# Will this change to a Trainium2 kernel pass its check?

The kernel runs 3 model parts in a row (gte, moonl, ernie) on the 8 cores of one Trainium2 chip. It is written with Tile and Bass and kept as a source tree under src/, which a build step joins into one file. The check builds it, runs it in the instruction-level simulator with the race detector on, and compares the outputs with a reference. The source before the change passes.

## The change

~~~diff
--- a/src/common/exchange.py
+++ b/src/common/exchange.py
@@ -1,12 +1,11 @@
 ALL = [list(range(8))]
-def send(tc, pieces, out):
-    with tc.collective(replica_groups=ALL, shared_outs=[out], sems=1) as cc:
-        total = 0
-        for dst, src, form, pattern in pieces:
-            total += cc.remote_dma_broadcast_einops(dst, src, remote_sem=cc.sems[0], **{form: pattern})
-        cc.wait_inc(cc.sems[0], total, acquire=[out])
-def gather(tc, out, mine):
-    send(tc, [(out, mine, "repeat", "R p f -> S p R f")], out)
-def scatter(tc, out, mine):
-    send(tc, [(out, mine, "rearrange", "R p S f -> S p R f")], out)
+def opened(tc, landing, sems):
+    return tc.collective(replica_groups=ALL, shared_outs=landing, sems=sems)
+def send(cc, sem, out, mine, form, pattern):
+    n = cc.remote_dma_broadcast_einops(out, mine, remote_sem=cc.sems[sem], **{form: pattern})
+    cc.wait_inc(cc.sems[sem], n, acquire=[out])
+def gather(cc, sem, out, mine):
+    send(cc, sem, out, mine, "repeat", "R p f -> S p R f")
+def scatter(cc, sem, out, mine):
+    send(cc, sem, out, mine, "rearrange", "R p S f -> S p R f")
 
--- a/src/schedule.py
+++ b/src/schedule.py
@@ -25,8 +25,12 @@
 def run(tc, ins, outs):
     nc = tc.nc
     a, s = Arena(nc), sems.alloc(tc)
-    c, g = consts.place(a), gte_plan.place(a)
-    y0_dram = nc.dram_tensor("y0_gathered", [8, 80, 768], BF)
+    c, g, m, e = consts.place(a), gte_plan.place(a), moonl_plan.place(a), ernie_plan.place(a)
+    y0_dram, y1_dram = nc.dram_tensor("y0_gathered", [8, 80, 768], BF), nc.dram_tensor("y1_gathered", [8, 64, 1024], BF)
+    landing = [t[:] for t in (*g.mix, g.x1_all, g.y_all, y0_dram, m.h_all, m.lk_all, m.mix, m.h2_all, m.y_all, y1_dram, e.x_all, e.z_all, e.y_all)]
+    with tc.manual_schedule(), exchange.opened(tc, landing, 14) as cc:
+        program(tc, nc, ins, outs, cc, a, s, c, g, m, e, y0_dram, y1_dram)
+def program(tc, nc, ins, outs, cc, a, s, c, g, m, e, y0_dram, y1_dram):
     pid = nc.sync.partition_id()
     gte_rows.run(tc, nc, c, g, a, s, ins, nc.vector.partition_id())
     consts.build(nc, c)
@@ -34,59 +38,56 @@
     gte_mix.load_weights(nc, g, ins)
     gte_ffn.load_weights(nc, g, ins)
     gte_project.run(tc, nc, c, g, a, s)
+    moonl_load.load_weights(nc, m, ins)
+    moonl_load.load_ffn_weights(nc, m, ins)
+    ernie_load.load_angles(nc, e, ins)
     consts.vector_columns(nc, c, a.bank_bf(7))
     gte_attend.run(nc, c, g, a)
-    exchange.send(tc, [(g.mix[i][:], g.mix_send[i][:], "rearrange", "R p S i -> S p R i") for i in range(1)], g.mix[0][:])
-    exchange.send(tc, [(g.mix[1][:], g.mix_send[1][:], "rearrange", "R p S i -> S p R i")], g.mix[1][:])
+    for i in range(2):
+        exchange.scatter(cc, i, g.mix[i][:], g.mix_send[i][:])
     gte_mix.run(nc, c, g, a)
-    exchange.gather(tc, g.x1_all[:], g.x1[:].rearrange("p m r -> p (m r)"))
+    exchange.gather(cc, 2, g.x1_all[:], g.x1[:].rearrange("p m r -> p (m r)"))
+    moonl_load.load_mix_weights(nc, m, ins)
+    moonl_load.load_angles(nc, m, ins, pid)
     gte_ffn.run(nc, g, a)
-    exchange.scatter(tc, g.y_all[:], g.y_send[:])
-    gte_finish.run(nc, c, g, a)
-    gte_finish.rows(nc, c, g, a)
-    exchange.send(tc, [(y0_dram[:], g.y0_rows[:], "repeat", "R p f -> S R p f")], y0_dram[:])
-    gte_finish.store(nc, y0_dram, outs[0])
-    m = moonl_plan.place(a)
-    y1_dram = nc.dram_tensor("y1_gathered", [8, 64, 1024], BF)
-    moonl_load.load_angles(nc, m, ins, pid)
-    moonl_load.load_weights(nc, m, ins)
-    moonl_load.load_mix_weights(nc, m, ins)
-    moonl_load.load_ffn_weights(nc, m, ins)
+    exchange.scatter(cc, 3, g.y_all[:], g.y_send[:])
     moonl_load.pack(nc, m)
     moonl_load.spread_angles(nc, m)
     moonl_load.turn_angles(nc, c, m, a)
     nc.gpsimd.memset(m.lk[:], 0.0)
+    gte_finish.run(nc, c, g, a)
     moonl_enter.normed(nc, c, m, a, g.y0)
-    exchange.gather(tc, m.h_all[:], m.h[:].rearrange("p k i -> p (k i)"))
+    exchange.gather(cc, 4, m.h_all[:], m.h[:].rearrange("p k i -> p (k i)"))
     moonl_enter.latents(nc, c, m, a)
-    exchange.send(tc, [(m.lk_all[:].rearrange("p k (r i) -> p k r i", r=8), m.lk[:], "repeat", "R p k i -> S p k R i")], m.lk_all[:])
+    exchange.send(cc, 5, m.lk_all[:].rearrange("p k (r i) -> p k r i", r=8), m.lk[:], "repeat", "R p k i -> S p k R i")
+    gte_finish.rows(nc, c, g, a)
+    exchange.send(cc, 6, y0_dram[:], g.y0_rows[:], "repeat", "R p f -> S R p f")
+    ernie_load.load_weights(nc, e, ins)
+    ernie_load.load_ffn_weights(nc, e, ins)
     moonl_project.run(nc, m, a)
     moonl_attend.run(nc, c, m, a)
-    exchange.scatter(tc, m.mix[:], m.mix_send[:])
-    moonl_mix.run(nc, c, m, a, g.y0)
-    exchange.gather(tc, m.h2_all[:], m.h2[:].rearrange("p k i -> p (k i)"))
-    moonl_ffn.run(nc, m, a)
-    exchange.scatter(tc, m.y_all[:], m.y_send[:])
-    moonl_finish.run(nc, c, m, a)
-    moonl_finish.rows(nc, c, m, a)
-    exchange.send(tc, [(y1_dram[:], m.y1_rows[:], "repeat", "R p f -> S R p f")], y1_dram[:])
-    nc.sync.dma_start(out=outs[1][:].rearrange("(r p) f -> r p f", r=8), in_=y1_dram[:])
-    e = ernie_plan.place(a)
-    ernie_load.load_angles(nc, e, ins)
-    ernie_load.load_weights(nc, e, ins)
-    ernie_load.load_ffn_weights(nc, e, ins)
+    exchange.scatter(cc, 7, m.mix[:], m.mix_send[:])
+    gte_finish.store(nc, y0_dram, outs[0])
     ernie_load.load_values(nc, e, ins)
     ernie_load.build_turn(nc, c, e, a.bank_bf(7))
+    moonl_mix.run(nc, c, m, a, g.y0)
+    exchange.gather(cc, 8, m.h2_all[:], m.h2[:].rearrange("p k i -> p (k i)"))
+    moonl_ffn.run(nc, m, a)
+    exchange.scatter(cc, 9, m.y_all[:], m.y_send[:])
     ernie_load.turn_keys(nc, c, e, a, ins)
+    moonl_finish.run(nc, c, m, a)
     ernie_enter.slices(nc, e, m.y1)
-    exchange.scatter(tc, e.x_all[:], e.x_send[:])
+    exchange.scatter(cc, 10, e.x_all[:], e.x_send[:])
+    moonl_finish.rows(nc, c, m, a)
     ernie_enter.normed(nc, c, e, a)
     ernie_enter.project(nc, c, e, a)
+    exchange.send(cc, 11, y1_dram[:], m.y1_rows[:], "repeat", "R p f -> S R p f")
     ernie_attend.run(nc, c, e, a)
     ernie_mix.part(nc, c, e, a)
-    exchange.gather(tc, e.z_all[:], e.z_part[:])
+    exchange.gather(cc, 12, e.z_all[:], e.z_part[:])
+    nc.sync.dma_start(out=outs[1][:].rearrange("(r p) f -> r p f", r=8), in_=y1_dram[:])
     ernie_mix.normed(nc, c, e, a)
     ernie_ffn.run(nc, e, a)
-    exchange.gather(tc, e.y_all[:], e.y_part[:])
+    exchange.gather(cc, 13, e.y_all[:], e.y_part[:])
     ernie_finish.run(nc, c, e, a, outs[2])
 
~~~

## Review

The diff moves moonl_plan.place and ernie_plan.place ahead of all work, opens one collective with 14 semaphores over 14 landing tensors, and wraps the program in tc.manual_schedule. Two loads for moonl, load_weights and load_ffn_weights, now precede gte_attend. Since schedule.py is one of the two changed files, what does its unchanged head show about the imports, the Arena and the semaphores?

~~~text
$ cat -n src/schedule.py | sed -n '1,60p'
1	from src.common import consts, exchange, sems
2	from src.common.arena import BF, Arena
3	from src.ernie import attend as ernie_attend
4	from src.ernie import enter as ernie_enter
5	from src.ernie import ffn as ernie_ffn
6	from src.ernie import finish as ernie_finish
7	from src.ernie import load as ernie_load
8	from src.ernie import mix as ernie_mix
9	from src.ernie import plan as ernie_plan
10	from src.gte import attend as gte_attend
11	from src.gte import ffn as gte_ffn
12	from src.gte import finish as gte_finish
13	from src.gte import mix as gte_mix
14	from src.gte import plan as gte_plan
15	from src.gte import project as gte_project
16	from src.gte import rows as gte_rows
17	from src.moonl import attend as moonl_attend
18	from src.moonl import enter as moonl_enter
19	from src.moonl import ffn as moonl_ffn
20	from src.moonl import finish as moonl_finish
21	from src.moonl import load as moonl_load
22	from src.moonl import mix as moonl_mix
23	from src.moonl import plan as moonl_plan
24	from src.moonl import project as moonl_project
25	def run(tc, ins, outs):
26	    nc = tc.nc
27	    a, s = Arena(nc), sems.alloc(tc)
28	    c, g = consts.place(a), gte_plan.place(a)
29	    y0_dram = nc.dram_tensor("y0_gathered", [8, 80, 768], BF)
30	    pid = nc.sync.partition_id()
31	    gte_rows.run(tc, nc, c, g, a, s, ins, nc.vector.partition_id())
32	    consts.build(nc, c)
33	    consts.load_vectors(nc, c, ins)
34	    gte_mix.load_weights(nc, g, ins)
35	    gte_ffn.load_weights(nc, g, ins)
36	    gte_project.run(tc, nc, c, g, a, s)
37	    consts.vector_columns(nc, c, a.bank_bf(7))
38	    gte_attend.run(nc, c, g, a)
39	    exchange.send(tc, [(g.mix[i][:], g.mix_send[i][:], "rearrange", "R p S i -> S p R i") for i in range(1)], g.mix[0][:])
40	    exchange.send(tc, [(g.mix[1][:], g.mix_send[1][:], "rearrange", "R p S i -> S p R i")], g.mix[1][:])
41	    gte_mix.run(nc, c, g, a)
42	    exchange.gather(tc, g.x1_all[:], g.x1[:].rearrange("p m r -> p (m r)"))
43	    gte_ffn.run(nc, g, a)
44	    exchange.scatter(tc, g.y_all[:], g.y_send[:])
45	    gte_finish.run(nc, c, g, a)
46	    gte_finish.rows(nc, c, g, a)
47	    exchange.send(tc, [(y0_dram[:], g.y0_rows[:], "repeat", "R p f -> S R p f")], y0_dram[:])
48	    gte_finish.store(nc, y0_dram, outs[0])
49	    m = moonl_plan.place(a)
50	    y1_dram = nc.dram_tensor("y1_gathered", [8, 64, 1024], BF)
51	    moonl_load.load_angles(nc, m, ins, pid)
52	    moonl_load.load_weights(nc, m, ins)
53	    moonl_load.load_mix_weights(nc, m, ins)
54	    moonl_load.load_ffn_weights(nc, m, ins)
55	    moonl_load.pack(nc, m)
56	    moonl_load.spread_angles(nc, m)
57	    moonl_load.turn_angles(nc, c, m, a)
58	    nc.gpsimd.memset(m.lk[:], 0.0)
59	    moonl_enter.normed(nc, c, m, a, g.y0)
60	    exchange.gather(tc, m.h_all[:], m.h[:].rearrange("p k i -> p (k i)"))
~~~

The head shows Arena from src/common/arena.py and sems.alloc from src/common/sems.py; lines 28 and 49 place gte first and moonl only after gte_finish.store at line 48. The change calls the same place functions together. Which lines of src/ place tiles or release them, and with what offsets?

~~~text
$ grep -rnE 'class Arena|def place|def (sbuf|bank|at|take|alloc)|offset|release|tile_pool|manual|priority|semaphore|wait_ge|then_inc' src
src/gte/project.py:9:            nc.tensor.wait_ge(s.dve[0], 4)
src/gte/project.py:14:            last.then_inc(s.pe[0], 1)
src/gte/project.py:17:            nc.tensor.wait_ge(s.dve[0], 8)
src/gte/project.py:21:        nc.tensor.matmul(out, p.one_row, p.bv[:], start=False, stop=True, skip_group_check=True).then_inc(s.pe[1], 1)
src/gte/project.py:30:        nc.vector.wait_ge(s.pool[0], max(0, 2 * g - 1))
src/gte/project.py:31:        nc.vector.wait_ge(s.pe[0], 3 * g + 1)
src/gte/project.py:32:        stt(p.t[0][:], plain, b[:, 0:1], cs[:, 0, cols], OP.add, OP.mult).then_inc(s.dve[0], 1)
src/gte/project.py:33:        nc.vector.wait_ge(s.pe[0], 3 * g + 2)
src/gte/project.py:34:        stt(p.t[1][:], swapped, b[:, 2:3], cs[:, 1, cols], OP.add, OP.mult).then_inc(s.dve[0], 1)
src/gte/project.py:35:        nc.vector.wait_ge(s.pool[0], 2 * g)
src/gte/project.py:36:        nc.vector.wait_ge(s.pe[0], 3 * g + 3)
src/gte/project.py:37:        stt(p.t[2][0:64, :], third[0:64], b[0:64, 1:2], cs[0:64, 0, cols], OP.add, OP.mult).then_inc(s.dve[0], 1)
src/gte/project.py:38:        stt(p.t[3][0:64, :], third[64:128], b[64:128, 1:2], cs[64:128, 1, cols], OP.add, OP.mult).then_inc(s.dve[0], 1)
src/gte/project.py:39:        nc.gpsimd.wait_ge(s.dve[0], 4 * g + 2)
src/gte/project.py:40:        nc.gpsimd.tensor_tensor(out[:, 0, cols], p.t[0][:], p.t[1][:], OP.add).then_inc(s.pool[0], 1)
src/gte/project.py:41:        nc.gpsimd.wait_ge(s.dve[0], 4 * g + 4)
src/gte/project.py:42:        nc.gpsimd.tensor_tensor(out[0:64, 1, cols], p.t[2][0:64, :], p.t[3][0:64, :], OP.add).then_inc(s.pool[0], 1)
src/gte/project.py:45:        nc.scalar.wait_ge(s.pe[1], j + n)
src/gte/project.py:47:        nc.scalar.copy(p.va[:, j : j + n, :, 0:64], src).then_inc(s.act[0], 1)
src/gte/project.py:52:        nc.gpsimd.memset(p.va[:, :, :, 64:128], 1.0).then_inc(s.pool[1], 1)
src/gte/rows.py:28:    nc.tensor.wait_ge(ready, 2)
src/gte/rows.py:30:        nc.tensor.wait_ge(*stream.there(s.load, t))
src/gte/rows.py:34:        last.then_inc(turned, 1)
src/gte/rows.py:37:            nc.scalar.wait_ge(turned, t + 1)
src/gte/rows.py:38:            nc.scalar.copy(out, src).then_inc(s.act[0], 1)
src/gte/rows.py:40:            nc.vector.wait_ge(turned, t + 1)
src/gte/rows.py:41:            nc.vector.tensor_copy(out, src).then_inc(s.dve[0], 1)
src/gte/rows.py:42:    nc.tensor.wait_ge(ready, 5)
src/gte/rows.py:47:        last.then_inc(turned, 1)
src/gte/rows.py:49:        nc.scalar.wait_ge(turned, 6 + i)
src/gte/rows.py:50:        nc.scalar.copy(out[:, 0, :, 64:80], bank[:, 0:128].rearrange("p (s i) -> p s i", i=16)).then_inc(s.act[0], 1)
src/gte/rows.py:51:        nc.scalar.copy(out[:, 0, :, 0:64], bank[:, 128:640].rearrange("p (s i) -> p s i", i=64)).then_inc(s.act[0], 1)
src/gte/rows.py:55:    nc.gpsimd.wait_ge(*stream.there(s.load, 5))
src/gte/rows.py:56:    nc.gpsimd.tensor_copy(flat, p.cs[:, 0].unsqueeze(2).broadcast_to([128, 5, 4, 32])).then_inc(s.pool[0], 1)
src/gte/rows.py:57:    nc.gpsimd.wait_ge(*stream.there(s.load, 6))
src/gte/rows.py:60:        nc.gpsimd.tensor_scalar(sin[:, :, :, side, :], src, sign, None, OP.mult).then_inc(s.pool[0], 1)
src/gte/rows.py:63:    nc.vector.wait_ge(*stream.there(s.load, BIAS + 1))
src/gte/rows.py:65:        nc.vector.wait_ge(*stream.there(s.load, i))
src/gte/rows.py:67:            copy.then_inc(packed, 1)
src/gte/rows.py:68:    nc.tensor.wait_ge(packed, 4)
(72 lines in all)
~~~

The grep was cut at 40 of 72 lines; they show hand-set semaphores in src/gte/project.py and src/gte/rows.py but not where tiles are placed. The first hazard is memory: moonl and ernie tiles now live beside gte tiles. From the import at schedule.py:14, what offsets does the gte plan give?

~~~text
$ cat -n src/gte/plan.py | sed -n '1,70p'
1	from types import SimpleNamespace
2	from src.common.arena import BF, F32
3	def place(a):
4	    p = SimpleNamespace()
5	    p.wq = a.at("w0", 0, "gte_wq", [128, 6, 384])
6	    p.wk = a.at("w0", 4608, "gte_wk", [128, 6, 384])
7	    p.wv = a.at("w0", 9216, "gte_wv", [128, 6, 192])
8	    p.wo_a = a.at("w0", 11520, "gte_wo_a", [128, 4, 768])
9	    p.wo_b = a.at("w0", 17664, "gte_wo_b", [64, 4, 768])
10	    p.gate = a.at("w0", 23808, "gte_gate", [128, 6, 384])
11	    p.up = a.at("w0", 28416, "gte_up", [128, 6, 384])
12	    p.down = a.at("w0", 33024, "gte_down", [128, 3, 768])
13	    p.rows = a.at("kv", 0, "gte_rows", [128, 5, 768])
14	    p.cs = a.at("kv", 7680, "gte_cs", [128, 2, 5, 32])
15	    p.cs4 = a.at("kv", 8320, "gte_cs4", [128, 2, 5, 128])
16	    p.xt = a.at("kv", 10880, "gte_xt", [128, 6, 640])
17	    p.xq = a.at("kv", 18560, "gte_xq", [128, 6, 320])
18	    p.cst = a.at("kv", 22400, "gte_cst", [128, 2, 640])
19	    p.csq = a.at("kv", 24960, "gte_csq", [128, 2, 320])
20	    p.qt = a.at("kv", 26240, "gte_qt", [128, 2, 320])
21	    p.kt = a.at("kv", 27520, "gte_kt", [128, 2, 640])
22	    p.va = a.at("kv", 30080, "gte_va", [128, 5, 3, 128])
23	    p.t = [a.at("kv", 33920 + 1280 * i, f"gte_t{i}", [128, 320], F32) for i in range(4)]
24	    p.brow = a.at("kv", 39040, "gte_brow", [1, 2, 384])
25	    p.bv = a.at("kv", 40576, "gte_bv", [1, 192])
26	    p.bcol = a.at("kv", 40960, "gte_bcol", [128, 6], F32)
27	    p.xown = a.at("kv", 40992, "gte_xown", [128, 6, 80])
28	    p.pt = [a.at("act", 3200 * i, f"gte_pt{i}", [128, 5, 320]) for i in range(3)]
29	    p.diag = [a.at("act", 17792 + 640 * i, f"gte_diag{i}", [128, 320]) for i in range(3)]
30	    p.negm = a.at("act", 19712, "gte_negm", [128, 16], F32)
31	    p.rec = a.at("act", 19776, "gte_rec", [64, 320], F32)
32	    p.mix_send = [a.at("act", 21056, "gte_mix_send0", [128, 8, 40]), a.at("act", 21696, "gte_mix_send1", [64, 8, 40])]
33	    p.mix = [a.at("rx", 27648, "gte_mix0", [128, 8, 40]), a.at("rx", 28288, "gte_mix1", [64, 8, 40])]
34	    p.zb = a.at("act", 22336, "gte_zb", [128, 6, 80])
35	    p.c = a.at("act", 23296, "gte_c", [128, 6, 80], F32)
36	    p.sq = a.at("act", 25216, "gte_sq", [128, 6, 80])
37	    p.r = a.at("act", 26176, "gte_r", [128, 80], F32)
38	    p.n = a.at("act", 26496, "gte_n", [128, 6, 80], F32)
39	    p.x1 = a.at("act", 28416, "gte_x1", [128, 6, 80])
40	    p.y0 = a.at("act", 29376, "gte_y0", [128, 6, 80])
41	    p.y0_rows = a.at("act", 30336, "gte_y0_rows", [80, 768])
42	    p.x1_all = a.at("rx", 0, "gte_x1_all", [128, 8, 480])
43	    p.act = [a.at("act", 31872 + 1280 * i, f"gte_act{i}", [128, 320], F32) for i in range(2)]
44	    p.hid = a.at("act", 34432, "gte_hid", [128, 3, 640])
45	    p.y_send = a.at("act", 0, "gte_y_send", [128, 8, 480])
46	    p.y_all = a.at("rx", 8192, "gte_y_all", [128, 8, 480])
47	    return p
~~~

schedule.py:23 imports the moonl plan, and its place is called before any gte work in the change. Which offsets does the moonl plan give, and does it share bytes with gte tiles by construction?

~~~text
$ cat -n src/moonl/plan.py | sed -n '1,60p'
1	from types import SimpleNamespace
2	from src.common.arena import BF, F32
3	def place(a):
4	    p = SimpleNamespace()
5	    p.wq = a.at("w1", 0, "moonl_wq", [128, 8, 192])
6	    p.wq4 = a.at("w1", 3072, "moonl_wq4", [128, 8, 256])
7	    p.wkv = a.at("w1", 7168, "moonl_wkv", [128, 8, 320])
8	    p.lift = a.at("w1", 12288, "moonl_lift", [128, 2, 256])
9	    p.lift4 = a.at("w1", 13312, "moonl_lift4", [128, 2, 256])
10	    p.gate = a.at("w1", 16384, "moonl_gate", [128, 8, 352])
11	    p.up = a.at("w1", 22016, "moonl_up", [128, 8, 352])
12	    p.down = a.at("w1", 27648, "moonl_down", [128, 3, 1024])
13	    p.wo = a.at("w0", 0, "moonl_wo", [128, 8, 1024])
14	    p.cs = a.at("act", 35840, "moonl_cs", [128, 2, 4, 16])
15	    p.cs8 = a.at("act", 36096, "moonl_cs8", [128, 2, 4, 128])
16	    p.cos = a.at("act", 38144, "moonl_cos", [128, 512])
17	    p.sin = a.at("act", 39168, "moonl_sin", [128, 512])
18	    p.own_cs = a.at("act", 40192, "moonl_own_cs", [64, 2, 16])
19	    p.own_cs4 = a.at("act", 40256, "moonl_own_cs4", [64, 2, 64])
20	    p.own_cos = a.at("act", 40512, "moonl_own_cos", [64, 64])
21	    p.own_sin = a.at("act", 40640, "moonl_own_sin", [64, 64])
22	    p.sq = a.at("act", 22336, "moonl_sq", [128, 8, 64])
23	    p.r = a.at("act", 23360, "moonl_r", [128, 64], F32)
24	    p.h = a.at("act", 23616, "moonl_h", [128, 8, 64])
25	    p.lk = a.at("act", 24640, "moonl_lk", [128, 3, 64])
26	    p.kt_own = [a.at("act", 25024 + 256 * i, f"moonl_kt_own{i}", [32, 64], F32) for i in range(2)]
27	    p.h_all = a.at("rx", 16384, "moonl_h_all", [128, 8, 512])
28	    p.lk_all = a.at("rx", 24576, "moonl_lk_all", [128, 3, 512])
29	    p.qt = [a.at("act", 1024 * h, f"moonl_qt{h}", [96, 512]) for h in range(2)]
30	    p.kt = [a.at("act", 2048 + 1024 * h, f"moonl_kt{h}", [96, 512]) for h in range(2)]
31	    p.t = [a.at("act", 4096 + 2048 * i, f"moonl_t{i}", [64, 512], F32) for i in range(2)]
32	    p.va = a.at("act", 8192, "moonl_va", [128, 4, 2, 128])
33	    p.pt = [a.at("act", 10240 + 2560 * h, f"moonl_pt{h}", [128, 1280]) for h in range(2)]
34	    p.diag = [a.at("act", 15360 + 1024 * h, f"moonl_diag{h}", [128, 512]) for h in range(2)]
35	    p.negm = a.at("act", 17408, "moonl_negm", [128, 8], F32)
36	    p.rec = a.at("act", 17440, "moonl_rec", [64, 512], F32)
37	    p.mix_send = a.at("act", 19488, "moonl_mix_send", [128, 8, 64])
38	    p.mix = a.at("rx", 27648, "moonl_mix", [128, 8, 64])
39	    p.z = a.at("act", 25536, "moonl_z", [128, 8, 64], F32)
40	    p.h2 = a.at("act", 27584, "moonl_h2", [128, 8, 64])
41	    p.h2_all = a.at("rx", 0, "moonl_h2_all", [128, 8, 512])
42	    p.act = [a.at("act", 28608 + 2048 * i, f"moonl_act{i}", [128, 512], F32) for i in range(2)]
43	    p.hid = a.at("act", 32704, "moonl_hid", [128, 3, 512])
44	    p.y_send = a.at("act", 0, "moonl_y_send", [128, 8, 512])
45	    p.y_all = a.at("rx", 8192, "moonl_y_all", [128, 8, 512])
46	    p.y1 = a.at("act", 20512, "moonl_y1", [128, 8, 64])
47	    p.y1_rows = a.at("act", 40768, "moonl_y1_rows", [64, 1024])
48	    return p
~~~

The plans show shared bytes: moonl_cs (act 35840, 256 bytes) lies inside gte_hid (act 34432, 3 x 640 x 2 = 3840 bytes, to 38272); moonl_wo (w0 0 to 16384) covers gte_wq, wk, wv and part of gte_wo_a. From the hunk that puts load_angles and load_mix_weights before gte_ffn.run: which tiles do these loads write, on which queues?

~~~text
$ cat -n src/moonl/load.py | sed -n '1,60p'
1	from concourse import bass, mybir
2	OP = mybir.AluOpType
3	def load_angles(nc, p, ins, pid):
4	    for i, name in enumerate(("moonl_cos", "moonl_sin")):
5	        nc.sync.dma_start(out=p.cs[:, i], in_=ins[name][:].rearrange("(t p) e -> p t e", p=128))
6	        nc.sync.dma_start(out=p.own_cs[:, i, :], in_=ins[name][bass.ds(pid * 64, 64), :])
7	def load_weights(nc, p, ins):
8	    by_rows = lambda name: ins[name][:].rearrange("(c p) n -> p c n", p=128)
9	    nc.sync.dma_start(out=p.wkv[:, :, 0:288], in_=by_rows("moonl_w_kv"))
10	    nc.sync.dma_start(out=p.wq[:], in_=by_rows("moonl_w_q"))
11	    nc.sync.dma_start(out=p.lift[:], in_=by_rows("moonl_w_lift"))
12	def load_ffn_weights(nc, p, ins):
13	    for w, name in ((p.gate, "gate"), (p.up, "up")):
14	        nc.sync.dma_start(out=w[:], in_=ins["moonl_w_" + name][:].rearrange("(c p) n -> p c n", p=128))
15	    down = ins["moonl_w_down"]
16	    nc.sync.dma_start(out=p.down[:, 0:2, :], in_=down[0:256, :].rearrange("(c p) n -> p c n", p=128))
17	    nc.sync.dma_start(out=p.down[0:96, 2, :], in_=down[256:352, :])
18	def load_mix_weights(nc, p, ins):
19	    nc.sync.dma_start(out=p.wo[:], in_=ins["moonl_w_o"][:].rearrange("(c p) n -> p c n", p=128))
20	def pack(nc, p):
21	    q = p.wq[:].rearrange("p c (h e) -> p c h e", h=2)
22	    nc.gpsimd.tensor_copy(p.wq4[:, :, 0:128].rearrange("p c (h e) -> p c h e", h=2), q[:, :, :, 0:64])
23	    nc.gpsimd.tensor_copy(p.wq4[:, :, 128:192].rearrange("p c (h e) -> p c h e", h=2), q[:, :, :, 64:96])
24	    for side in range(2):
25	        out = p.wq4[:, :, 192:256].rearrange("p c (h s e) -> p c h s e", h=2, s=2)[:, :, :, side, :]
26	        nc.gpsimd.tensor_copy(out, q[:, :, :, 80 - 16 * side : 96 - 16 * side])
27	        nc.gpsimd.tensor_copy(p.wkv[:, :, 288 + 16 * side : 304 + 16 * side], p.wkv[:, :, 272 - 16 * side : 288 - 16 * side])
28	    lift = p.lift[:].rearrange("p c (h s e) -> p c h s e", h=2, s=2)
29	    for s in range(2):
30	        nc.gpsimd.tensor_copy(p.lift4[:, :, 128 * s : 128 * s + 128].rearrange("p c (h e) -> p c h e", h=2), lift[:, :, :, s, :])
31	def spread_angles(nc, p):
32	    for cs, out, n in ((p.cs, p.cs8, 8), (p.own_cs, p.own_cs4, 4)):
33	        q = out[:].rearrange("p i t (q e) -> p i t q e", q=n) if n == 8 else out[:].rearrange("p i (q e) -> p i q e", q=n)
34	        for k in range(n):
35	            nc.gpsimd.tensor_copy(q[:, 0, ..., k, :], cs[:, 0])
36	            nc.gpsimd.tensor_scalar(q[:, 1, ..., k, :], cs[:, 1], (-1.0, 1.0)[k % 2], None, OP.mult)
37	def turn_angles(nc, c, p, a):
38	    for i, (out, own) in enumerate(((p.cos, p.own_cos), (p.sin, p.own_sin))):
39	        bank = a.bank_bf(6 + i)
40	        for t in range(4):
41	            nc.tensor.transpose(bank[:, 128 * t : 128 * t + 128], p.cs8[:, i, t, :], c.ident[:])
42	        nc.tensor.transpose(bank[0:64, 512:576], p.own_cs4[:, i, :], c.ident[0:64, 0:64])
43	        nc.vector.tensor_copy(out[:], bank[:, 0:512])
44	        nc.vector.tensor_copy(own[:], bank[0:64, 512:576])
~~~

The other side of the shared bytes is the gte feed-forward step, imported at schedule.py:11 and run after load_angles in the change. Which tiles does it write and read, on which engines, and does it write all of gte_hid?

~~~text
$ cat -n src/gte/ffn.py | sed -n '1,40p'
1	from concourse import mybir
2	OP, ACT = mybir.AluOpType, mybir.ActivationFunctionType
3	def load_weights(nc, p, ins):
4	    nc.sync.dma_start(out=p.gate[:], in_=ins["gte_w_gate"][:].rearrange("(c p) n -> p c n", p=128))
5	    nc.sync.dma_start(out=p.up[:], in_=ins["gte_w_up"][:].rearrange("(c p) n -> p c n", p=128))
6	    nc.sync.dma_start(out=p.down[:], in_=ins["gte_w_down"][:].rearrange("(c p) n -> p c n", p=128))
7	def run(nc, p, a):
8	    x = p.x1_all[:].rearrange("p r (k i) -> p r k i", k=6)
9	    for f in range(3):
10	        for n in range(2):
11	            gate, up = a.bank(2 * (n % 2))[:, 0:320], a.bank(2 * (n % 2) + 1)[:, 0:320]
12	            for out, w in ((gate, p.gate), (up, p.up)):
13	                for k in range(6):
14	                    nc.tensor.matmul(out, w[:, k, 128 * f : 128 * f + 128], x[:, 4 * n : 4 * n + 4, k, :], start=k == 0, stop=k == 5)
15	            nc.scalar.activation(p.act[n][:], gate, ACT.Gelu_apprx_tanh)
16	            nc.vector.tensor_tensor(p.hid[:, f, 320 * n : 320 * n + 320], p.act[n][:], up, OP.mult)
17	    y = p.y_send[:].rearrange("p s (m i) -> p s m i", m=6)
18	    for m in range(6):
19	        for n in range(2):
20	            out = a.bank(4 + (2 * m + n) % 4)[:, 0:320]
21	            for f in range(3):
22	                nc.tensor.matmul(out, p.down[:, f, 128 * m : 128 * m + 128], p.hid[:, f, 320 * n : 320 * n + 320], start=f == 0, stop=f == 2)
23	            to, src = y[:, 4 * n : 4 * n + 4, m, :], out.rearrange("p (s i) -> p s i", s=4)
24	            if n:
25	                nc.scalar.copy(to, src)
26	            else:
27	                nc.vector.tensor_copy(to, src)
~~~

The plans call a.at(region, offset, name, shape) and schedule.py:2 imports Arena from src/common/arena.py. The outcome of two tensors on one range of bytes depends on it. How does at turn an offset into a tensor, and does it check, track or forbid overlap?

~~~text
$ cat -n src/common/arena.py | sed -n '1,50p'
1	from concourse import mybir
2	BF, F32 = mybir.dt.bfloat16, mybir.dt.float32
3	REGIONS = {
4	    "const": (0, 4096),
5	    "w0": (4096, 38912),
6	    "w1": (43008, 33792),
7	    "w2": (76800, 18432),
8	    "kv": (95232, 42240),
9	    "rx": (137472, 28928),
10	    "act": (166400, 45312),
11	}
12	SIZE = 211712
13	class Arena:
14	    def __init__(self, nc):
15	        slab = nc.alloc_sbuf_tensor("arena", [128, SIZE], mybir.dt.uint8)
16	        self.nc, self.base = nc, nc.lookup_mloc(slab).addr
17	        self.pair = [nc.alloc_psum_tensor(f"pair{i}", [128, 1024], F32) for i in range(4)]
18	    def at(self, region, offset, name, shape, dtype=BF):
19	        start, size = REGIONS[region]
20	        bytes_ = mybir.dt.size(dtype)
21	        for n in shape[1:]:
22	            bytes_ *= n
23	        assert offset % 32 == 0 and offset + bytes_ <= size, (region, name, offset, bytes_)
24	        return self.nc.alloc_sbuf_tensor_at(name, shape, dtype, offset=self.base + start + offset)
25	    def bank(self, i):
26	        return self.pair[i // 2][:, 512 * (i % 2) : 512 * (i % 2) + 512]
27	    def bank_bf(self, i):
28	        return self.bank(i).bitcast(BF)
~~~

moonl/load.py:5 writes p.cs on nc.sync; gte/ffn.py:16 writes hid on nc.vector, where f=1, n=0 covers act 35712 to 36352, all of moonl_cs (35840 to 36096), before spread_angles (load.py:35-36) reads it. Arena.at checks region bounds, not overlap. Which library lines define alloc_sbuf_tensor_at, manual_schedule, and reads of bytes of another tensor?

~~~text
$ grep -rnE 'def (alloc_sbuf_tensor_at|manual_schedule|collective)\b|shared_outs|stale|another tensor|uninit|unwritten|overwritten|[Oo]wner(ship)? of (the )?(byte|mem)' lib/concourse
(library or docs, not printed)
~~~

The diff also runs ernie_load.load_angles before gte_attend and ernie loads before moonl_project; schedule.py:9 imports the ernie plan. Which regions hold the early-written ernie tiles, and which gte or moonl tiles lie on those bytes?

~~~text
$ cat -n src/ernie/plan.py | sed -n '1,60p'
1	from types import SimpleNamespace
2	from src.common.arena import BF, F32
3	def place(a):
4	    p = SimpleNamespace()
5	    p.wq = a.at("w0", 16384, "ernie_wq", [128, 8, 1024])
6	    p.wk = a.at("w0", 32768, "ernie_wk", [128, 8, 128])
7	    p.wv = a.at("w0", 34816, "ernie_wv", [128, 8, 128])
8	    p.wo = a.at("w1", 0, "ernie_wo", [128, 8, 1024])
9	    p.gate = a.at("w2", 0, "ernie_gate", [128, 8, 384])
10	    p.up = a.at("w2", 6144, "ernie_up", [128, 8, 384])
11	    p.down = a.at("w2", 12288, "ernie_down", [128, 3, 1024])
12	    p.v = a.at("kv", 0, "ernie_v", [128, 6, 11, 128])
13	    p.kt = a.at("kv", 16896, "ernie_kt", [128, 6, 1408])
14	    p.k = [a.at("kv", 33792 + 2816 * i, f"ernie_k{i}", [128, 11, 128]) for i in range(3)]
15	    p.x_send = a.at("act", 8192, "ernie_x_send", [128, 8, 48])
16	    p.x_all = a.at("rx", 16384, "ernie_x_all", [128, 8, 48])
17	    p.sq = a.at("act", 8960, "ernie_sq", [128, 8, 24])
18	    p.r = a.at("act", 9344, "ernie_r", [128, 24], F32)
19	    p.h = a.at("act", 9440, "ernie_h", [128, 8, 6])
20	    p.qk = a.at("act", 9536, "ernie_qk", [128, 54])
21	    p.qkr = a.at("act", 9664, "ernie_qkr", [128, 54])
22	    p.vn = a.at("act", 9792, "ernie_vn", [128, 6], F32)
23	    p.top = a.at("act", 9824, "ernie_top", [128, 48])
24	    p.negm = a.at("act", 9920, "ernie_negm", [48, 1], F32)
25	    p.diag = a.at("act", 9952, "ernie_diag", [48, 48])
26	    p.pt = a.at("act", 10048, "ernie_pt", [128, 6, 11, 8])
27	    p.pn = a.at("act", 11104, "ernie_pn", [128, 48], F32)
28	    p.tot = a.at("act", 11296, "ernie_tot", [128, 48], F32)
29	    p.o = a.at("act", 11488, "ernie_o", [128, 48], F32)
30	    p.mix = a.at("act", 11680, "ernie_mix", [128, 48])
31	    p.z_part = a.at("act", 11776, "ernie_z_part", [128, 48], F32)
32	    p.z_all = a.at("rx", 17408, "ernie_z_all", [128, 8, 48], F32)
33	    p.z = a.at("act", 11968, "ernie_z", [128, 8, 24], F32)
34	    p.h2 = a.at("act", 12736, "ernie_h2", [128, 8, 24])
35	    p.act = a.at("act", 13120, "ernie_act", [128, 72], F32)
36	    p.hid = a.at("act", 13408, "ernie_hid", [128, 3, 24])
37	    p.y_part = a.at("act", 13568, "ernie_y_part", [128, 192], F32)
38	    p.y_all = a.at("rx", 19456, "ernie_y_all", [128, 8, 192], F32)
39	    p.y = a.at("act", 14336, "ernie_y", [128, 192], F32)
40	    p.y2 = a.at("act", 15104, "ernie_y2", [128, 8, 24])
41	    p.y2_rows = a.at("act", 42816, "ernie_y2_rows", [24, 1024])
42	    p.cs = a.at("const", 2720, "ernie_cs", [2, 64])
43	    p.cs2 = a.at("const", 2848, "ernie_cs2", [2, 128])
44	    p.cols = a.at("const", 3104, "ernie_cols", [128, 2], F32)
45	    p.turn_a = a.at("const", 3136, "ernie_turn_a", [128, 128])
46	    return p
~~~

The ernie plan puts ernie_wo at w1 0 to 16384, over moonl_wq, wq4, wkv and the lifts, and moonl_lk (act 24640) lies in gte_c (23296 to 25216). The library grep was cut and showed a check_uninitialized_reads switch in timeline_sim.py, no rule. Do the library lines say whether a tensor read over another tensor's newer bytes is reported or merely returns them?

~~~text
$ grep -rnE 'check_uninitialized_reads.*(if|when|report)|clobber|other tensor|different (tensor|tile|owner)|bytes of another|now belong|overlapping (tensor|alloc|address|memory)|last (written|writer)|def alloc_sbuf_tensor_at|alias(es|ed|ing) (tensor|mem|sbuf|address)' lib/concourse
(library or docs, not printed)
~~~

The diff places ernie_load.load_weights before moonl_project.run and ernie_wo shares w1 with moonl weights. Which ernie function loads wo, and on what queue?

~~~text
$ cat -n src/ernie/load.py | sed -n '1,50p'
1	from concourse import mybir
2	OP = mybir.AluOpType
3	def load_angles(nc, p, ins):
4	    nc.sync.dma_start(out=p.cs[0:1, :], in_=ins["ernie_cos"][:])
5	    nc.sync.dma_start(out=p.cs[1:2, :], in_=ins["ernie_sin"][:])
6	def build_turn(nc, c, p, bank_bf):
7	    pairs = p.cs2[:].rearrange("p (i two) -> p i two", two=2)
8	    for side in range(2):
9	        nc.gpsimd.tensor_copy(pairs[:, :, side], p.cs[:])
10	    nc.tensor.transpose(bank_bf[:, 0:2], p.cs2[:], c.ident[0:2, 0:2])
11	    nc.vector.tensor_copy(p.cols[:], bank_bf[:, 0:2])
12	    nc.gpsimd.tensor_scalar(p.turn_a[:], c.swap_signed[:], p.cols[:, 1:2], None, OP.mult)
13	    nc.gpsimd.tensor_scalar(c.turn[:], c.ident[:], p.cols[:, 0:1], None, OP.mult)
14	    nc.gpsimd.tensor_tensor(c.turn[:], c.turn[:], p.turn_a[:], OP.add)
15	def load_weights(nc, p, ins):
16	    for w, name in ((p.wq, "q"), (p.wk, "k"), (p.wv, "v"), (p.wo, "o")):
17	        nc.sync.dma_start(out=w[:], in_=ins["ernie_w_" + name][:].rearrange("(c p) n -> p c n", p=128))
18	def load_ffn_weights(nc, p, ins):
19	    for w, name in ((p.gate, "gate"), (p.up, "up"), (p.down, "down")):
20	        nc.sync.dma_start(out=w[:], in_=ins["ernie_w_" + name][:].rearrange("(c p) n -> p c n", p=128))
21	def load_values(nc, p, ins):
22	    for u in range(6):
23	        nc.sync.dma_start(out=p.v[:, u], in_=ins["ernie_v_past"][u, 0].rearrange("(p j) e -> p j e", p=128))
24	def turn_keys(nc, c, p, a, ins):
25	    for u in range(6):
26	        k = p.k[u % 3]
27	        nc.sync.dma_start(out=k[:], in_=ins["ernie_k_past"][u, 0].rearrange("(p j) e -> p j e", p=128))
28	        both = a.pair[u % 2][:].bitcast(p.k[0].dtype)
29	        for j in range(11):
30	            nc.tensor.transpose(both[:, 128 * j : 128 * j + 128], k[:, j, :], c.ident[:])
31	        if u % 2:
32	            nc.scalar.copy(p.kt[:, u, :], both[:, 0:1408])
33	        else:
34	            nc.vector.tensor_copy(p.kt[:, u, :], both[:, 0:1408])
~~~

load.py:15-17 of ernie loads wo on nc.sync; whether moonl_project reads those w1 bytes later stays unread, as does gte_finish and gte_c. bass_interp_rust.pyi:461-462 say of the interpreter's byte tracker that, with its check of uninitialized reads on (the default), a read raises if some other tensor was the last to write the bytes. Do docs/ lines say that Tile under manual_schedule orders accesses to overlapping addresses of different tensors?

~~~text
$ grep -rnE 'alloc_sbuf_tensor_at|manual_schedule|last written|overlapping|same (bytes|address)|by address|physical (bytes|address)|another tensor' docs
(library or docs, not printed)
~~~

02-tile.md:154, in its list for critical sections with done=, says that tensors which alloc_sbuf_tensor_at put on common bytes under differing names count as aliases, and that Tile orders accesses to them outside the body of such a section and at its edges. Line 184 says that manual_schedule without engines= holds every engine to the written order, while Tile adds the waits for data. Does the check report the read of moonl_cs at load.py:35 after gte/ffn.py:16 wrote gte_hid over it?

## Verdict

1. The change puts moonl_load.load_angles before gte_ffn.run, while spread_angles stays after it. Before, load_angles followed gte_finish.store (schedule.py:48, 51), so gte_hid was already written.
2. Placement: gte_hid is act 34432, 3 x 640 x 2 = 3840 bytes, to 38272 (gte/plan.py:44). moonl_cs is act 35840, 2 x 4 x 16 x 2 = 256 bytes, to 36096 (moonl/plan.py:14). arena.py:23-24 checks region bounds, not overlap.
3. load.py:5 fills moonl_cs on nc.sync. Then gte/ffn.py:16 on nc.vector, at f=1, n=0, writes 34432 + 1280 = 35712 to 36352, which covers moonl_cs. Then load.py:35-36 reads moonl_cs on nc.gpsimd, with no reload in between.
4. Race on these bytes: outside the body of a critical section and at its edges, Tile orders accesses to aliases, that is tensors which alloc_sbuf_tensor_at put on common bytes under differing names (02-tile.md:154), and adds data waits under manual_schedule (line 184). Ordering saves the sequence but not the angles.
5. bass_interp_rust.pyi:461 says a read of bytes last written through another tensor raises by default. This weighs most: bad read.
6. Open: ernie_wo (w1 0 to 16384) is loaded before moonl_project, over moonl_wq to lift4; the reads there were not opened. moonl_lk (act 24640) lies in gte_c, and its memset now precedes gte_finish, which was not opened. Both would likely be bad reads too.
7. Open: the semaphore counts of the single collective and its overlapping landing tensors (rx 0, 8192, 16384, 27648), and the new queue orders, were not followed into the library.

Forecast: bad read.

## The check

~~~text
tile_stack_gte_moonl_ernie.py: 34 modules, 1034 lines
E   concourse.bass_interp.WorkerFailure: Worker process crashed during simulation: 1 (exit code 1), 2 (exit code 1), 3 (exit code 1), 4 (exit code 1), 5 (exit code 1), 6 (exit code 1), 7 (exit code 1), 8 (exit code 1)
E   Worker 1 raised RuntimeError: Attempt to read data for sbuf tensor timed_kernel/moonl_cs_168 (id: 81) accessed memory that's potentially conflicting with
E     - timed_kernel/gte_hid_156 (debug: Some(OpDebugInfo(OpDebugInfoData { op_name: None, tensorizer_id: None, filename: Some("tile_stack_gte_moonl_ernie.py"), lineno: Some(27), bass_funcname: Some("common_arena__Arena.at"), kernel_name: Some("test_tile_stack_gte_moonl_ernie:timed_kernel"), 
E    [len(self.mem_ids) = 164]
E   caused by RuntimeError: in instruction I-924: OpDebugInfo(OpDebugInfoData { op_name: None, tensorizer_id: None, filename: Some("tile_stack_gte_moonl_ernie.py"), lineno: Some(822), bass_funcname: Some("moonl_load__spread_angles"), kernel_name: Some("test_tile_stack_gte_moonl_ernie:timed_kernel"), 
E   (The other workers' errors are in this exception's `raised`, and on stderr.)
1 failed
~~~

## Finding the cause

The check confirmed the bad read: spread_angles read moonl_cs under newer bytes of gte_hid. The trace left ernie_wo over the moonl weights and moonl_lk over gte_c open. Which lines of src/moonl read p.wq, wq4, wkv, lift, lift4 or wo, and which lines touch p.lk or the angle tiles?

~~~text
$ grep -rnE 'p\.(wq|wq4|wkv|lift|lift4|wo|gate|up|down|lk|cos|sin|own_cos|own_sin|kt_own|sq|r|h|qt|kt)\b' src/moonl
src/moonl/mix.py:12:            nc.tensor.matmul(z[:, m, :], p.wo[:, r, 128 * m : 128 * m + 128], p.mix[:, r, :], start=False, stop=r == 7)
src/moonl/mix.py:13:    nc.scalar.activation(p.sq[:], z, ACT.Square)
src/moonl/mix.py:15:    norm.rms_scale(nc, c, p.sq, range(8), c.eps_wide[:], a.bank(3)[:, 0:64], p.r[:])
src/moonl/mix.py:16:    norm.rms_apply(nc, p.z, consts.columns(c, "moonl_g_m"), p.r[:], p.h2, range(8))
src/moonl/project.py:8:            nc.tensor.matmul(out, p.wq4[:, k, 128 * m : 128 * m + 128], h[:, :, k, :], start=k == 0, stop=k == 7)
src/moonl/project.py:10:        nc.scalar.copy(p.qt[head][0:64, :], plain[64 * head : 64 * head + 64])
src/moonl/project.py:11:    nc.vector.tensor_tensor(p.t[0][:], turned[0:64], p.cos[0:64, :], OP.mult)
src/moonl/project.py:12:    nc.vector.tensor_tensor(p.t[1][:], turned[64:128], p.sin[64:128, :], OP.mult)
src/moonl/project.py:15:        nc.vector.tensor_tensor(p.qt[head][64:96, :], p.t[0][half, :], p.t[1][half, :], OP.add)
src/moonl/project.py:20:        nc.tensor.matmul(out, p.lift4[:, k, 0:128], lat[:, k, :], start=k == 0, stop=k == 1)
src/moonl/project.py:22:        nc.scalar.copy(p.kt[head][0:64, :], out[64 * head : 64 * head + 64])
src/moonl/project.py:23:        nc.vector.tensor_copy(p.kt[head][64:96, :], lat[0:32, 2, :])
src/moonl/project.py:28:            nc.tensor.matmul(bank[:, j, :], p.lk_all[:, k, 128 * j : 128 * j + 128], p.lift4[:, k, 128:256], start=k == 0, stop=k == 1)
src/moonl/plan.py:5:    p.wq = a.at("w1", 0, "moonl_wq", [128, 8, 192])
src/moonl/plan.py:6:    p.wq4 = a.at("w1", 3072, "moonl_wq4", [128, 8, 256])
src/moonl/plan.py:7:    p.wkv = a.at("w1", 7168, "moonl_wkv", [128, 8, 320])
src/moonl/plan.py:8:    p.lift = a.at("w1", 12288, "moonl_lift", [128, 2, 256])
src/moonl/plan.py:9:    p.lift4 = a.at("w1", 13312, "moonl_lift4", [128, 2, 256])
src/moonl/plan.py:10:    p.gate = a.at("w1", 16384, "moonl_gate", [128, 8, 352])
src/moonl/plan.py:11:    p.up = a.at("w1", 22016, "moonl_up", [128, 8, 352])
src/moonl/plan.py:12:    p.down = a.at("w1", 27648, "moonl_down", [128, 3, 1024])
src/moonl/plan.py:13:    p.wo = a.at("w0", 0, "moonl_wo", [128, 8, 1024])
src/moonl/plan.py:16:    p.cos = a.at("act", 38144, "moonl_cos", [128, 512])
src/moonl/plan.py:17:    p.sin = a.at("act", 39168, "moonl_sin", [128, 512])
src/moonl/plan.py:20:    p.own_cos = a.at("act", 40512, "moonl_own_cos", [64, 64])
src/moonl/plan.py:21:    p.own_sin = a.at("act", 40640, "moonl_own_sin", [64, 64])
src/moonl/plan.py:22:    p.sq = a.at("act", 22336, "moonl_sq", [128, 8, 64])
src/moonl/plan.py:23:    p.r = a.at("act", 23360, "moonl_r", [128, 64], F32)
src/moonl/plan.py:24:    p.h = a.at("act", 23616, "moonl_h", [128, 8, 64])
src/moonl/plan.py:25:    p.lk = a.at("act", 24640, "moonl_lk", [128, 3, 64])
src/moonl/plan.py:26:    p.kt_own = [a.at("act", 25024 + 256 * i, f"moonl_kt_own{i}", [32, 64], F32) for i in range(2)]
src/moonl/plan.py:29:    p.qt = [a.at("act", 1024 * h, f"moonl_qt{h}", [96, 512]) for h in range(2)]
src/moonl/plan.py:30:    p.kt = [a.at("act", 2048 + 1024 * h, f"moonl_kt{h}", [96, 512]) for h in range(2)]
src/moonl/enter.py:9:    nc.scalar.activation(p.sq[:, 0:6, :], x, ACT.Square)
src/moonl/enter.py:10:    norm.rms_scale(nc, c, p.sq, FOLD, c.eps_wide[:], a.bank(4)[:, 0:64], p.r[:])
src/moonl/enter.py:12:    norm.rms_apply(nc, x, gain, p.r[:], p.h, FOLD)
src/moonl/enter.py:17:            nc.tensor.matmul(down[0 : hi - lo, m, :], p.wkv[:, k, lo:hi], p.h[:, k, :], start=k == 0, stop=k == 7)
src/moonl/enter.py:18:    nc.scalar.activation(p.sq[:, 0:2, :], down[:, 0:2, :], ACT.Square)
src/moonl/enter.py:19:    norm.rms_scale(nc, c, p.sq, (0, 1), c.eps_latent[:], a.bank(4)[:, 0:64], p.r[:])
src/moonl/enter.py:20:    norm.rms_apply(nc, down, consts.columns(c, "moonl_g_c"), p.r[:], p.lk, (0, 1))
(62 lines in all)
~~~

The diff puts the memset of moonl_lk ahead of gte_finish.run, and moonl_lk at act 24640 lies inside gte_c. Does gte_finish write gte_c after that memset?

~~~text
$ cat -n src/gte/finish.py | sed -n '1,50p'
1	from src.common import consts, norm
2	from src.gte.mix import scratch
3	def run(nc, c, p, a):
4	    flat = a.bank(0)[:, 0:480]
5	    for r in range(8):
6	        nc.tensor.matmul(flat, c.ident[:], p.y_all[:, r, :], start=r == 0, stop=False)
7	    nc.tensor.matmul(flat, c.ident[:], p.x1[:].rearrange("p m r -> p (m r)"), start=False, stop=True)
8	    z = flat.rearrange("p (m r) -> p m r", m=6)
9	    stat = [a.bank(1)[:, 0:80], a.bank(2)[:, 0:80]]
10	    norm.layer_norm(nc, c, z, scratch(p), consts.columns(c, "gte_g_m"), consts.columns(c, "gte_b_m"), c.eps_gte[:], stat, p.y0[:])
11	def rows(nc, c, p, a):
12	    bank = a.bank_bf(3)
13	    for m in range(6):
14	        nc.tensor.transpose(bank[0:80, 128 * m : 128 * m + 128], p.y0[:, m, :], c.ident[:])
15	    nc.vector.tensor_copy(p.y0_rows[:], bank[0:80, 0:768])
16	def store(nc, gathered, out):
17	    nc.sync.dma_start(out=out[128:640, :].rearrange("(s i) d -> s i d", s=8), in_=gathered[:, 0:64, :])
18	    nc.sync.dma_start(out=out[0:128, :].rearrange("(s i) d -> s i d", s=8), in_=gathered[:, 64:80, :])
~~~

A cure that moves gte_hid within the act region needs the complete list of tiles there. Which lines of src/ touch hid, call a.at on rx, const or w2, or place raw tensors in another way?

~~~text
$ grep -rnE 'a\.at\("(rx|const|w2)|alloc_sbuf_tensor|alloc_psum_tensor|^from src.*arena|p\.hid\b|\.hid\[' src
src/gte/plan.py:2:from src.common.arena import BF, F32
src/gte/plan.py:33:    p.mix = [a.at("rx", 27648, "gte_mix0", [128, 8, 40]), a.at("rx", 28288, "gte_mix1", [64, 8, 40])]
src/gte/plan.py:42:    p.x1_all = a.at("rx", 0, "gte_x1_all", [128, 8, 480])
src/gte/plan.py:44:    p.hid = a.at("act", 34432, "gte_hid", [128, 3, 640])
src/gte/plan.py:46:    p.y_all = a.at("rx", 8192, "gte_y_all", [128, 8, 480])
src/gte/ffn.py:16:            nc.vector.tensor_tensor(p.hid[:, f, 320 * n : 320 * n + 320], p.act[n][:], up, OP.mult)
src/gte/ffn.py:22:                nc.tensor.matmul(out, p.down[:, f, 128 * m : 128 * m + 128], p.hid[:, f, 320 * n : 320 * n + 320], start=f == 0, stop=f == 2)
src/ernie/plan.py:2:from src.common.arena import BF, F32
src/ernie/plan.py:9:    p.gate = a.at("w2", 0, "ernie_gate", [128, 8, 384])
src/ernie/plan.py:10:    p.up = a.at("w2", 6144, "ernie_up", [128, 8, 384])
src/ernie/plan.py:11:    p.down = a.at("w2", 12288, "ernie_down", [128, 3, 1024])
src/ernie/plan.py:16:    p.x_all = a.at("rx", 16384, "ernie_x_all", [128, 8, 48])
src/ernie/plan.py:32:    p.z_all = a.at("rx", 17408, "ernie_z_all", [128, 8, 48], F32)
src/ernie/plan.py:36:    p.hid = a.at("act", 13408, "ernie_hid", [128, 3, 24])
src/ernie/plan.py:38:    p.y_all = a.at("rx", 19456, "ernie_y_all", [128, 8, 192], F32)
src/ernie/plan.py:42:    p.cs = a.at("const", 2720, "ernie_cs", [2, 64])
src/ernie/plan.py:43:    p.cs2 = a.at("const", 2848, "ernie_cs2", [2, 128])
src/ernie/plan.py:44:    p.cols = a.at("const", 3104, "ernie_cols", [128, 2], F32)
src/ernie/plan.py:45:    p.turn_a = a.at("const", 3136, "ernie_turn_a", [128, 128])
src/ernie/ffn.py:10:    nc.vector.tensor_tensor(p.hid[:].rearrange("p f i -> p (f i)"), p.act[:], up, OP.mult)
src/ernie/ffn.py:13:            nc.tensor.matmul(y[:, 24 * m : 24 * m + 24], p.down[:, f, 128 * m : 128 * m + 128], p.hid[:, f, :], start=f == 0, stop=f == 2)
src/moonl/plan.py:2:from src.common.arena import BF, F32
src/moonl/plan.py:27:    p.h_all = a.at("rx", 16384, "moonl_h_all", [128, 8, 512])
src/moonl/plan.py:28:    p.lk_all = a.at("rx", 24576, "moonl_lk_all", [128, 3, 512])
src/moonl/plan.py:38:    p.mix = a.at("rx", 27648, "moonl_mix", [128, 8, 64])
src/moonl/plan.py:41:    p.h2_all = a.at("rx", 0, "moonl_h2_all", [128, 8, 512])
src/moonl/plan.py:43:    p.hid = a.at("act", 32704, "moonl_hid", [128, 3, 512])
src/moonl/plan.py:45:    p.y_all = a.at("rx", 8192, "moonl_y_all", [128, 8, 512])
src/moonl/ffn.py:12:        nc.vector.tensor_tensor(p.hid[0:n, f, :], p.act[f % 2][0:n, :], up, OP.mult)
src/moonl/ffn.py:17:            nc.tensor.matmul(out, p.down[0:n, f, 128 * m : 128 * m + 128], p.hid[0:n, f, :], start=f == 0, stop=f == 2)
src/schedule.py:2:from src.common.arena import BF, Arena
src/common/arena.py:15:        slab = nc.alloc_sbuf_tensor("arena", [128, SIZE], mybir.dt.uint8)
src/common/arena.py:17:        self.pair = [nc.alloc_psum_tensor(f"pair{i}", [128, 1024], F32) for i in range(4)]
src/common/arena.py:24:        return self.nc.alloc_sbuf_tensor_at(name, shape, dtype, offset=self.base + start + offset)
src/common/consts.py:3:from src.common.arena import BF, F32
src/common/consts.py:13:        ident=a.at("const", 0, "ident", [128, 128]),
src/common/consts.py:14:        ones=a.at("const", 256, "ones", [128, 128]),
src/common/consts.py:15:        mask=a.at("const", 512, "mask", [128, 128]),
src/common/consts.py:16:        mask_t=a.at("const", 768, "mask_t", [128, 128]),
src/common/consts.py:17:        half=a.at("const", 1024, "half", [128, 128]),
(48 lines in all)
~~~

gte_finish.run writes through scratch(p) of gte/mix.py; moonl/project.py reads wq4 and lift4 after the ernie_wo load. The diff also loads ernie_cs (const 2720) ahead of vector_columns. Which const tiles does consts.place set, and does vector_columns read a staging tile over those bytes?

~~~text
$ cat -n src/common/consts.py | sed -n '1,70p'
1	from types import SimpleNamespace
2	from concourse import mybir
3	from src.common.arena import BF, F32
4	OP = mybir.AluOpType
5	NEG = -1e30
6	VECTORS = [
7	    ("gte_g_a", 6, 768**0.5), ("gte_g_m", 6, 768**0.5), ("gte_b_a", 6, 1.0), ("gte_b_m", 6, 1.0), ("moonl_g_c", 2, 16.0),
8	    ("moonl_g_a", 8, 32.0), ("moonl_g_m", 8, 32.0), ("ernie_g_a", 8, 32.0), ("ernie_g_m", 8, 32.0),
9	]
10	ROWS = 58
11	def place(a):
12	    return SimpleNamespace(
13	        ident=a.at("const", 0, "ident", [128, 128]),
14	        ones=a.at("const", 256, "ones", [128, 128]),
15	        mask=a.at("const", 512, "mask", [128, 128]),
16	        mask_t=a.at("const", 768, "mask_t", [128, 128]),
17	        half=a.at("const", 1024, "half", [128, 128]),
18	        swap_signed=a.at("const", 1280, "swap_signed", [128, 128]),
19	        turn=a.at("const", 1536, "turn", [128, 128]),
20	        rows=a.at("const", 1792, "vec_rows", [ROWS, 128]),
21	        cols=a.at("const", 2048, "vec_cols", [128, ROWS], F32),
22	        zeros=a.at("const", 2304, "zeros", [128, 128]),
23	        eps_gte=a.at("const", 2624, "eps_gte", [128, 1], F32),
24	        eps_wide=a.at("const", 2656, "eps_wide", [128, 1], F32),
25	        eps_latent=a.at("const", 2688, "eps_latent", [128, 1], F32),
26	    )
27	def load_vectors(nc, c, ins):
28	    row = 0
29	    for name, n, _ in VECTORS:
30	        nc.sync.dma_start(out=c.rows[row : row + n, :], in_=ins[name][:].rearrange("(c p) -> c p", p=128))
31	        row += n
32	def build(nc, c):
33	    nc.gpsimd.memset(c.zeros[:], 0.0)
34	    for t, value in ((c.eps_gte, 768 * 1e-5), (c.eps_wide, 1024 * 1e-6), (c.eps_latent, 256 * 1e-6)):
35	        nc.gpsimd.memset(t[:], value)
36	    pick = dict(pattern=[[-1, 128]], base=0, channel_multiplier=1)
37	    nc.gpsimd.affine_select(c.mask[:], c.zeros[:], compare_op=OP.is_ge, fill=NEG, **pick)
38	    nc.gpsimd.affine_select(c.mask_t[:], c.zeros[:], compare_op=OP.is_ge, fill=NEG, pattern=[[1, 128]], base=0, channel_multiplier=-1)
39	    nc.gpsimd.tensor_scalar(c.half[:], c.ident[:], 0.5, None, OP.mult)
40	    pairs, swapped = (t[:].rearrange("p (i two) -> p i two", two=2) for t in (c.ident, c.swap_signed))
41	    nc.gpsimd.tensor_scalar(swapped[:, :, 0], pairs[:, :, 1], -1.0, None, OP.mult)
42	    nc.gpsimd.tensor_copy(swapped[:, :, 1], pairs[:, :, 0])
43	def vector_columns(nc, c, bank_bf):
44	    nc.tensor.transpose(bank_bf[:, 0:ROWS], c.rows[:], c.ident[0:ROWS, 0:ROWS])
45	    row = 0
46	    for _, n, scale in VECTORS:
47	        nc.vector.tensor_scalar(c.cols[:, row : row + n], bank_bf[:, row : row + n], scale, None, OP.mult)
48	        row += n
49	def columns(c, name):
50	    row = 0
51	    for other, n, _ in VECTORS:
52	        if other == name:
53	            return c.cols[:, row : row + n]
54	        row += n
55	    raise KeyError(name)
~~~

gte/finish.py:2 and 10 take scratch from gte/mix.py. Which tiles does scratch hand to layer_norm, and is gte_c among them?

~~~text
$ cat -n src/gte/mix.py | sed -n '1,40p'
1	from types import SimpleNamespace
2	from src.common import consts, norm
3	def load_weights(nc, p, ins):
4	    by_group = ins["gte_w_o"][:].rearrange("(g f) n -> f g n", g=4)
5	    nc.sync.dma_start(out=p.wo_a[:], in_=by_group[0:128])
6	    nc.sync.dma_start(out=p.wo_b[:], in_=by_group[128:192])
7	def scratch(p):
8	    return SimpleNamespace(zb=p.zb[:], c=p.c[:], sq=p.sq[:], r=p.r[:], n=p.n[:])
9	def run(nc, c, p, a):
10	    z = a.bank(2)[:, 0:480].rearrange("p (m r) -> p m r", m=6)
11	    nc.tensor.matmul(a.bank(2)[:, 0:480], c.ident[:], p.xown[:].rearrange("p k i -> p (k i)"), start=True, stop=False, skip_group_check=True)
12	    for m in range(6):
13	        cols = slice(128 * m, 128 * m + 128)
14	        for g in range(4):
15	            nc.tensor.matmul(z[:, m, :], p.wo_a[:, g, cols], p.mix[0][:, 2 * g : 2 * g + 2, :], start=False, stop=False, skip_group_check=True)
16	            nc.tensor.matmul(z[:, m, :], p.wo_b[:, g, cols], p.mix[1][:, 2 * g : 2 * g + 2, :], start=False, stop=g == 3, skip_group_check=True)
17	    stat = [a.bank(3)[:, 0:80], a.bank(4)[:, 0:80]]
18	    norm.layer_norm(nc, c, z, scratch(p), consts.columns(c, "gte_g_a"), consts.columns(c, "gte_b_a"), c.eps_gte[:], stat, p.x1[:])
~~~

The moonl grep was cut at 40 of 62 lines. Which lines of src/moonl outside the plan and load use the w1 weights or moonl_lk?

~~~text
$ grep -rnE 'p\.(wq4?|wkv|lift4?|lk|kt_own|cs8?|cos|sin|own_[a-z0-9]+)\[.*(matmul|transpose|OP\.)|matmul.*p\.(wq4?|wkv|lift4?)|p\.lk\b|own_(cos|sin)' src/moonl
src/moonl/project.py:8:            nc.tensor.matmul(out, p.wq4[:, k, 128 * m : 128 * m + 128], h[:, :, k, :], start=k == 0, stop=k == 7)
src/moonl/project.py:11:    nc.vector.tensor_tensor(p.t[0][:], turned[0:64], p.cos[0:64, :], OP.mult)
src/moonl/project.py:12:    nc.vector.tensor_tensor(p.t[1][:], turned[64:128], p.sin[64:128, :], OP.mult)
src/moonl/project.py:20:        nc.tensor.matmul(out, p.lift4[:, k, 0:128], lat[:, k, :], start=k == 0, stop=k == 1)
src/moonl/project.py:28:            nc.tensor.matmul(bank[:, j, :], p.lk_all[:, k, 128 * j : 128 * j + 128], p.lift4[:, k, 128:256], start=k == 0, stop=k == 1)
src/moonl/plan.py:20:    p.own_cos = a.at("act", 40512, "moonl_own_cos", [64, 64])
src/moonl/plan.py:21:    p.own_sin = a.at("act", 40640, "moonl_own_sin", [64, 64])
src/moonl/plan.py:25:    p.lk = a.at("act", 24640, "moonl_lk", [128, 3, 64])
src/moonl/enter.py:17:            nc.tensor.matmul(down[0 : hi - lo, m, :], p.wkv[:, k, lo:hi], p.h[:, k, :], start=k == 0, stop=k == 7)
src/moonl/enter.py:20:    norm.rms_apply(nc, down, consts.columns(c, "moonl_g_c"), p.r[:], p.lk, (0, 1))
src/moonl/enter.py:21:    nc.vector.tensor_tensor(p.kt_own[0][:], down[0:32, 2, :], p.own_cos[0:32, :], OP.mult)
src/moonl/enter.py:22:    nc.vector.tensor_tensor(p.kt_own[1][:], down[32:64, 2, :], p.own_sin[32:64, :], OP.mult)
src/moonl/enter.py:23:    nc.vector.tensor_tensor(p.lk[0:32, 2, :], p.kt_own[0][:], p.kt_own[1][:], OP.add)
src/moonl/load.py:38:    for i, (out, own) in enumerate(((p.cos, p.own_cos), (p.sin, p.own_sin))):
~~~

The check counts what layer_norm writes before any read of moonl_lk. Which tiles does layer_norm in src/common/norm.py write, and over what range?

~~~text
$ grep -rnE . src/common/norm.py
1:from concourse import mybir
2:OP, ACT = mybir.AluOpType, mybir.ActivationFunctionType
3:def sum_features(nc, c, out, squares, order):
4:    for i, chunk in enumerate(order):
5:        nc.tensor.matmul(out, c.ones[:], squares[:, chunk, :], start=i == 0, stop=i == len(order) - 1)
6:def over_chunks(ap, chunks):
7:    return ap.unsqueeze(1).broadcast_to([ap.shape[0], chunks, ap.shape[1]])
8:def layer_norm(nc, c, z, t, gain, bias, eps, stat, out):
9:    n, rows = z.shape[1], z.shape[2]
10:    width = 128 * n
11:    nc.scalar.copy(t.zb, z)
12:    nc.vector.tensor_copy(t.n, z)
13:    sum_features(nc, c, stat[0], t.zb, range(n))
14:    nc.vector.scalar_tensor_tensor(t.c, over_chunks(stat[0], n), -1.0 / width, t.n, OP.mult, OP.add)
15:    nc.scalar.activation(t.sq, t.c, ACT.Square)
16:    sum_features(nc, c, stat[1], t.sq, range(n))
17:    rsqrt(nc, t.r, stat[1], eps)
18:    nc.vector.tensor_tensor(t.n, t.c, over_chunks(t.r, n), OP.mult)
19:    for i in range(n):
20:        nc.vector.tensor_scalar(out[:, i, :], t.n[:, i, :], gain[:, i : i + 1], bias[:, i : i + 1], OP.mult, OP.add)
21:def rsqrt(nc, out, total, eps):
22:    nc.scalar.activation(out, total, ACT.Ln, bias=eps)
23:    nc.scalar.activation(out, out, ACT.Exp, scale=-0.5)
24:def rms_scale(nc, c, squares, order, eps, stat, r):
25:    sum_features(nc, c, stat, squares, order)
26:    rsqrt(nc, r, stat, eps)
27:def rms_apply(nc, z, gain, r, out, order):
28:    for i, chunk in enumerate(order):
29:        nc.vector.scalar_tensor_tensor(out[:, i, :], z[:, chunk, :], gain[:, i : i + 1], r, OP.mult, OP.mult)
~~~

norm.py:14 writes the whole of gte_c, and scratch (gte/mix.py:8) hands it over, so gte_finish overwrites moonl_lk after its memset. consts.py places its last tile at 2688, below ernie_cs at 2720, so no overlap there. project.py:8, 20 and 28 read wq4 and lift4 after the ernie_wo load. Does the check pass with the three orders or places mended?

The message names moonl_cs, read in spread_angles, over bytes of gte_hid. The change loads moonl_cs (act 35840 to 36096) before gte_ffn.run; gte/ffn.py:16 then writes gte_hid (act 34432 to 38272) over it. Two more early writes lead to reads of the same kind: the memset of moonl_lk (act 24640 to 25024) now precedes gte_finish.run, whose layer_norm writes gte_c (23296 to 25216; norm.py:14), and ernie_load.load_weights fills ernie_wo (w1 0 to 16384) before moonl_project.run reads wq4 and lift4 there (project.py:8, 20, 28). The cure puts gte_hid at act 9600, behind gte_pt (3 x 3200 = 9600), ending at 13440, and moves the memset behind gte_finish.run and ernie_load.load_weights behind moonl_project.run.

~~~diff
--- a/src/gte/plan.py
+++ b/src/gte/plan.py
@@ -41,7 +41,7 @@
     p.y0_rows = a.at("act", 30336, "gte_y0_rows", [80, 768])
     p.x1_all = a.at("rx", 0, "gte_x1_all", [128, 8, 480])
     p.act = [a.at("act", 31872 + 1280 * i, f"gte_act{i}", [128, 320], F32) for i in range(2)]
-    p.hid = a.at("act", 34432, "gte_hid", [128, 3, 640])
+    p.hid = a.at("act", 9600, "gte_hid", [128, 3, 640])
     p.y_send = a.at("act", 0, "gte_y_send", [128, 8, 480])
     p.y_all = a.at("rx", 8192, "gte_y_all", [128, 8, 480])
     return p
--- a/src/schedule.py
+++ b/src/schedule.py
@@ -54,17 +54,17 @@
     moonl_load.pack(nc, m)
     moonl_load.spread_angles(nc, m)
     moonl_load.turn_angles(nc, c, m, a)
+    gte_finish.run(nc, c, g, a)
     nc.gpsimd.memset(m.lk[:], 0.0)
-    gte_finish.run(nc, c, g, a)
     moonl_enter.normed(nc, c, m, a, g.y0)
     exchange.gather(cc, 4, m.h_all[:], m.h[:].rearrange("p k i -> p (k i)"))
     moonl_enter.latents(nc, c, m, a)
     exchange.send(cc, 5, m.lk_all[:].rearrange("p k (r i) -> p k r i", r=8), m.lk[:], "repeat", "R p k i -> S p k R i")
     gte_finish.rows(nc, c, g, a)
     exchange.send(cc, 6, y0_dram[:], g.y0_rows[:], "repeat", "R p f -> S R p f")
-    ernie_load.load_weights(nc, e, ins)
     ernie_load.load_ffn_weights(nc, e, ins)
     moonl_project.run(nc, m, a)
+    ernie_load.load_weights(nc, e, ins)
     moonl_attend.run(nc, c, m, a)
     exchange.scatter(cc, 7, m.mix[:], m.mix_send[:])
     gte_finish.store(nc, y0_dram, outs[0])
~~~

The reads of moonl_cs, moonl_lk, wq4 and lift4 should find their own bytes. The check will likely pass; what remains unread is how the single collective treats landing tensors that share rx bytes, so a race there is the main way it could still fail.

~~~text
tile_stack_gte_moonl_ernie.py: 34 modules, 1034 lines
Relative error of output 0 in the simulator: 3.593e-03
Relative error of output 1 in the simulator: 6.305e-03
Relative error of output 2 in the simulator: 8.138e-03
1 passed
~~~

The fix was run again with one part left out at a time (lines of the changed kernel):
- src/gte/plan.py:44: needed; without it: E   concourse.bass_interp.WorkerFailure: Worker process crashed during simulation: 1 (exit code 1), 2 (exit code 1), 3 (exit code 1), 4 (exit code 1), 5 (exit code 1), 6 (exit code 1), 7 (exit code 1)
- src/schedule.py:57: needed; without it: E   concourse.bass_interp.WorkerFailure: Worker process crashed during simulation: 1 (exit code 1), 2 (exit code 1), 3 (exit code 1), 4 (exit code 1), 5 (exit code 1), 6 (exit code 1), 7 (exit code 1)
- src/schedule.py:58: needed; without it: E   concourse.bass_interp.WorkerFailure: Worker process crashed during simulation: 1 (exit code 1), 2 (exit code 1), 3 (exit code 1), 4 (exit code 1), 5 (exit code 1), 6 (exit code 1), 7 (exit code 1)
- src/schedule.py:65: needed; without it: E   concourse.bass_interp.WorkerFailure: Worker process crashed during simulation: 1 (exit code 1), 2 (exit code 1), 3 (exit code 1), 4 (exit code 1), 5 (exit code 1), 6 (exit code 1), 7 (exit code 1)
- src/schedule.py:68: needed; without it: E   concourse.bass_interp.WorkerFailure: Worker process crashed during simulation: 1 (exit code 1), 2 (exit code 1), 3 (exit code 1), 4 (exit code 1), 5 (exit code 1), 7 (exit code 1), 8 (exit code 1)

## Why

The change moves moonl_load.load_angles ahead of gte_ffn.run and leaves spread_angles behind it. moonl_cs (act 35840 to 36096) lies inside gte_hid (act 34432 to 38272), so the write at gte/ffn.py:16 covers the loaded angles before spread_angles reads them. The changed kernel's run bears this out: its message names moonl_cs, gte_hid and spread_angles. By the source, the moonl_lk memset ahead of gte_c's write and the ernie_wo load ahead of the reads of wq4 and lift4 repeat the pattern. The passing fix needed each part, but the printed failures without one name no tile, so they do not isolate these two. For moonl_cs, the run failed where gte_hid's write fell between fill and read on shared bytes, and passed where that write came before the fill or lay elsewhere.

Read before the verdict: src/schedule.py:1-60, src/gte/plan.py:1-70, src/moonl/plan.py:1-60, src/moonl/load.py:1-60, src/gte/ffn.py:1-40, src/common/arena.py:1-50, src/ernie/plan.py:1-60, src/ernie/load.py:1-50.
